# Will this change to a Trainium2 kernel pass its check?

The kernel runs 3 model parts in a row (gte, moonl, ernie) on the 8 cores of one Trainium2 chip. It is written with Tile and Bass and kept as a source tree under src/, which a build step joins into one file. The check builds it, runs it in the instruction-level simulator with the race detector on, and compares the outputs with a reference. The source before the change passes.

## The change

~~~diff
--- a/src/common/warm.py
+++ b/src/common/warm.py
@@ -1,5 +1,5 @@
 from src.common.isa import spread
 def keep(k, n, bank):
-    for _ in range(n):
+    for _ in range(n + 1):
         k.nc.tensor.matmul(k.bank.f32(bank, 512).rearrange("p (x n) -> p x n", x=4), k.c.ones[:], spread(k.c.ones[:], 1, 4), start=True, stop=True)
 
~~~

## Review

The diff adds one more warm-up matmul to each call of keep, written to the f32 view of a bank passed by the caller. Which lines of src/ call keep, and with which counts and banks?

~~~text
$ grep -rnE 'keep\b|warm' src
src/gte/turn.py:3:from src.common import warm
src/gte/turn.py:26:        warm.keep(k, WARM[n], 5)
src/gte/mlp.py:1:from src.common import exchange, mlp, norms, warm
src/gte/mlp.py:22:    warm.keep(k, 6, 1)
src/gte/oproj.py:1:from src.common import exchange, norms, warm
src/gte/oproj.py:13:    warm.keep(k, 6, 5)
src/gte/oproj.py:22:    warm.keep(k, 2, 5)
src/gte/oproj.py:30:    warm.keep(k, 7, 5)
src/moonl/inp.py:1:from src.common import warm
src/moonl/inp.py:21:    warm.keep(k, 5, 7)
src/moonl/oproj.py:1:from src.common import exchange, warm
src/moonl/oproj.py:15:    warm.keep(k, 6, 5)
src/moonl/oproj.py:20:    warm.keep(k, 2, 5)
src/moonl/oproj.py:26:    warm.keep(k, 4, 5)
src/moonl/oproj.py:28:    warm.keep(k, 7, 5)
src/schedule.py:3:from src.common import exchange, warm
src/schedule.py:86:    warm.keep(k, 6, 7)
src/common/warm.py:2:def keep(k, n, bank):
src/common/norms.py:1:from src.common import warm
src/common/norms.py:16:    warm.keep(k, 3, idle)
src/common/norms.py:19:    warm.keep(k, 4, idle)
~~~

The grep listed the callers: banks 1, 5, 7 and a variable idle, with counts 2 to 7 and WARM[n] at src/gte/turn.py line 26. That call takes its count from a table, so what is WARM?

~~~text
$ cat -n src/gte/turn.py | sed -n '1,60p'
1	from src.common.isa import ALU, spread
2	from src.common.stream import landed
3	from src.common import warm
4	from src.gte.loads import ORDER
5	WARM = (2, 2, 1, 0, 0)
6	def place(engine_copy, dst, src, tile):
7	    for part in range(2):
8	        col = (128 * tile - 128 + 64 * part) % 640
9	        out = dst[:, :, col : col + 64].rearrange("p t (r j) -> p t r j", r=8)
10	        last = engine_copy(out, src[:, :, 64 * part : 64 * part + 64].rearrange("p t (j r) -> p t r j", r=8))
11	    return last
12	def x_bank(k, n):
13	    return k.bank.all[:, 1024 * (n % 2) : 1024 * (n % 2) + 1024].rearrange("p (b n) -> p b n", b=2)[:, :, 0:384].rearrange("p b (t n) -> p b t n", t=3)
14	def table_bank(k, j):
15	    return k.bank.bf(2 + j, 640)
16	def pe(k, tiles):
17	    pe, g, s = k.nc.tensor, k.g, k.s
18	    pe.wait_ge(s.boot, 17)
19	    for n in tiles:
20	        landed(k, pe, f"x{ORDER[n]}")
21	        if n >= 2:
22	            pe.wait_ge(s.xt_a if n % 2 else s.xt_d, n // 2)
23	        for t in range(6):
24	            last = pe.matmul(x_bank(k, n)[:, t // 3, t % 3, :], g.x[:, ORDER[n], t::6], k.c.id[:], start=True, stop=True)
25	        last.then_inc(s.xp, 1)
26	        warm.keep(k, WARM[n], 5)
27	def pe_biases(k):
28	    pe, s = k.nc.tensor, k.s
29	    pe.wait_ge(s.par_in, 64)
30	    for part in range(2):
31	        last = pe.transpose(k.bank.bf(4, 2, at=2 * part), k.c.b_rows[:, 128 * part : 128 * part + 128], k.c.id[:2, :2])
32	    last.then_inc(s.csp, 1)
33	def pe_tables(k):
34	    pe, g, s = k.nc.tensor, k.g, k.s
35	    pe.wait_ge(s.xt_a, 2)
36	    pe.wait_ge(s.cs4, 3)
37	    for j in range(2):
38	        for tile in range(5):
39	            last = pe.transpose(table_bank(k, j)[:, 128 * tile : 128 * tile + 128], g.cs4[:, tile, j, :], k.c.id[:])
40	        last.then_inc(s.csp, 1)
41	def pe_own(k):
42	    pe, g, s = k.nc.tensor, k.g, k.s
43	    landed(k, pe, "xo")
44	    pe.wait_ge(s.dg, 8)
45	    for t in range(6):
46	        last = pe.transpose(k.bank.bf(1, 480)[:, 80 * t : 80 * t + 80], g.xo[:, t * 128 : t * 128 + 128], k.c.id[:80, :80])
47	    last.then_inc(s.own, 1)
48	def evacuate(k, engine_copy, engine, n, sem):
49	    engine.wait_ge(k.s.xp, n + 1)
50	    for b in range(2):
51	        last = place(engine_copy, k.g.xT[:, 3 * b : 3 * b + 3], x_bank(k, n)[:, b], ORDER[n])
52	    last.then_inc(sem, 1)
53	def table(k, engine_copy, engine, j, dst):
54	    engine.wait_ge(k.s.csp, j + 2)
55	    for tile in range(5):
56	        last = place(engine_copy, dst[:].unsqueeze(1), table_bank(k, j)[:, 128 * tile : 128 * tile + 128].unsqueeze(1), tile)
57	    last.then_inc(k.s.tab, 1)
58	def dve(k):
59	    nc, c, s = k.nc, k.c, k.s
60	    nc.vector.wait_ge(s.boot, 16)
~~~

WARM is (2, 2, 1, 0, 0), so tiles n=3 and n=4 wrote nothing to bank 5 before and write once now; no wait stands between line 25 and line 26. What order do the tensor-engine calls take around the keep call of src/schedule.py line 86, and where does turn.pe run?

~~~text
$ cat -n src/schedule.py | sed -n '55,134p'
55	def pool(k):
56	    nc, s = k.nc, k.s
57	    consts.pool(k)
58	    g_qkv.pool_fill(k)
59	    g_qkv.pool(k, k.g.wkh, k.g.wk, "wk")
60	    g_turn.pool(k)
61	    g_qkv.pool(k, k.g.wqh, k.g.wq, "wq")
62	    exchange.hello(k)
63	    consts.pool_loads(k)
64	    attention.pool(k, k.ga)
65	    g_attn.pool(k)
66	    g_oproj.pool(k)
67	    m_reorder.pool(k)
68	    g_mlp.pool(k)
69	    m_inp.pool(k)
70	    m_proj.pool(k)
71	    m_lift.pool(k)
72	    g_rows.pool(k)
73	    attention.pool(k, k.ma)
74	    e_mlp.clear(k)
75	    m_attn.pool(k)
76	    m_oproj.pool(k)
77	    m_mlp.pool(k)
78	    m_rows.pool(k)
79	    e_oproj.pool(k)
80	    e_mlp.pool(k)
81	    for sem, sends in ((s.s_mpart, 3), (s.s_y, 1), (s.sent, 7)):
82	        nc.gpsimd.wait_ge(sem, sends * SENT)
83	def pe(k):
84	    k.pid_pe = k.nc.tensor.partition_id()
85	    k.nc.tensor.wait_ge(k.s.ones, 1)
86	    warm.keep(k, 6, 7)
87	    g_turn.pe(k, (0, 1, 2))
88	    g_turn.pe_biases(k)
89	    g_qkv.pe(k, 0)
90	    g_turn.pe(k, (3, 4))
91	    g_turn.pe_tables(k)
92	    g_qkv.pe(k, 1)
93	    g_qkv.pe(k, 2)
94	    g_qkv.pe_values(k)
95	    g_attn.pe(k, k.ga)
96	    g_turn.pe_own(k)
97	    params.pe(k)
98	    g_oproj.pe(k)
99	    g_mlp.pe(k)
100	    m_inp.pe(k)
101	    m_proj.pe(k)
102	    g_rows.pe(k)
103	    e_keys.pe(k)
104	    m_lift.pe(k)
105	    m_attn.pe(k, k.ma)
106	    m_oproj.pe(k)
107	    m_mlp.pe(k)
108	    m_rows.pe(k)
109	    e_qkv.pe(k)
110	    e_attn.pe(k)
111	    e_oproj.pe(k)
112	    e_mlp.pe(k)
113	    e_mlp.finish_pe(k)
114	def act(k):
115	    consts.act_loads(k)
116	    k.nc.scalar.preload_act_table_set("natural_log_exp_and_others")
117	    g_turn.act(k)
118	    g_qkv.act(k)
119	    attention.act(k, k.ga)
120	    g_turn.act_own(k)
121	    g_oproj.act(k)
122	    g_mlp.act(k)
123	    m_inp.act(k)
124	    m_proj.act(k)
125	    e_keys.act(k)
126	    m_lift.act(k)
127	    attention.act(k, k.ma)
128	    m_oproj.act(k)
129	    m_mlp.act(k)
130	    m_rows.act(k)
131	    e_qkv.act(k)
132	    e_attn.act(k)
133	    e_oproj.act(k)
134	    e_mlp.act(k)
~~~

Line 89 runs g_qkv.pe(k, 0) before line 90 runs turn.pe for tiles 3 and 4, whose warm count rises from 0 to 1 on bank 5. Which banks does g_qkv.pe(k, 0) write, and who reads them?

~~~text
$ cat -n src/gte/qkv.py | sed -n '1,80p'
1	from concourse import bass
2	from src.common.isa import ACT, ALU, spread
3	from src.common.stream import landed
4	BANKS = ((4, 5), (6, 7), (0, 1))
5	VBANKS = ((2, (0, 1)), (3, (2, 3)), (4, (4,)))
6	def block_bank(k, b, part):
7	    return k.bank.f32(BANKS[b][part], 320)
8	def v_bank(k, i):
9	    bank, tiles = VBANKS[i]
10	    return k.bank.f32(bank, 192 * len(tiles)).rearrange("p (t n) -> p t n", n=192)
11	def pe(k, b):
12	    pe, g, s = k.nc.tensor, k.g, k.s
13	    mine = k.pid_pe % 2
14	    if b == 0:
15	        pe.wait_ge(s.xt_d, 2)
16	        pe.wait_ge(s.xt_a, 1)
17	        pe.wait_ge(s.wh, 4)
18	        pe.wait_ge(s.par, 1)
19	    elif b == 1:
20	        pe.wait_ge(s.xt_a, 2)
21	        pe.wait_ge(s.xt_d, 3)
22	    else:
23	        pe.wait_ge(s.wh, 8)
24	    cols = bass.ds(mine * 320, 320) if b == 2 else slice(320 * b, 320 * b + 320)
25	    w = g.wqh if b == 2 else g.wkh
26	    for part in range(2):
27	        for t in range(6):
28	            last = pe.matmul(block_bank(k, b, part), w[:, t, part, :], g.xT[:, t, cols], start=t == 0, stop=t == 5)
29	        last.then_inc(s.qk, 1)
30	def pe_values(k):
31	    pe, g, s = k.nc.tensor, k.g, k.s
32	    landed(k, pe, "wv")
33	    landed(k, pe, "bv")
34	    pe.wait_ge(s.tab, 2)
35	    for i, (_, tiles) in enumerate(VBANKS):
36	        if i == 2:
37	            pe.wait_ge(s.raw, 1)
38	        for j, tile in enumerate(tiles):
39	            pe.matmul(v_bank(k, i)[:, j], k.c.ones[0:1, :], g.bv[:], start=True, stop=False)
40	            for t in range(6):
41	                last = pe.matmul(v_bank(k, i)[:, j], g.xT[:, t, tile * 128 : tile * 128 + 128], g.wv[:, t, :], start=False, stop=t == 5)
42	        last.then_inc(s.vp, 1)
43	def act(k):
44	    act, g, s = k.nc.scalar, k.g, k.s
45	    act.wait_ge(s.par, 1)
46	    for b in range(3):
47	        for part in range(2):
48	            act.wait_ge(s.qk, 2 * b + part + 1)
49	            j = 2 * part + (b < 2)
50	            act.activation(g.raw[:, b, part, :], block_bank(k, b, part), ACT.Identity, bias=k.c.qkb[:, j : j + 1]).then_inc(s.raw, 1)
51	    act.wait_ge(s.ones, 2)
52	    for i, (_, tiles) in enumerate(VBANKS):
53	        act.wait_ge(s.vp, i + 1)
54	        act.copy(g.v[:, tiles[0] : tiles[-1] + 1, :, 0:64], v_bank(k, i).rearrange("p t (h d) -> p t h d", h=3)).then_inc(s.vv, 1)
55	def rotate(k, b, out, cols):
56	    dve, g, s = k.nc.vector, k.g, k.s
57	    both = lambda ap: spread(ap, 1, 2)
58	    dve.wait_ge(s.rp, 4 * b)
59	    dve.wait_ge(s.raw, 2 * b + 2)
60	    x = g.raw[:, b]
61	    dve.tensor_tensor(g.t[:, 1][0:64], x[64:128], both(g.sinT[64:128, cols]), op=ALU.mult).then_inc(s.rp, 1)
62	    dve.tensor_tensor(g.t[:, 1][64:128], x[0:64], both(g.sinT[0:64, cols]), op=ALU.mult).then_inc(s.rp, 1)
63	    dve.tensor_tensor(g.t[:, 0], x, both(g.cosT[:, cols]), op=ALU.mult).then_inc(s.rp, 1)
64	    dve.wait_ge(s.rp, 4 * b + 3)
65	    dve.tensor_tensor(out, g.t[:, 0], g.t[:, 1], op=ALU.add).then_inc(s.rp, 1)
66	def dve(k):
67	    dve, g, s = k.nc.vector, k.g, k.s
68	    dve.wait_ge(s.tab, 2)
69	    for b in range(2):
70	        cols = slice(320 * b, 320 * b + 320)
71	        rotate(k, b, g.kk[:, :, cols], cols)
72	    rotate(k, 2, g.q[:], bass.ds(k.pid_dve % 2 * 320, 320))
73	    dve.wait_ge(s.rp, 12)
74	    for j, (out, cols) in enumerate(((slice(0, 320), slice(0, 320)), (slice(320, 384), slice(256, 320)), (slice(384, 640), slice(0, 256)))):
75	        dve.tensor_scalar(g.qm[:, out], g.q[:, 0, cols], k.c.pick[:, min(j, 1) : min(j, 1) + 1], None, op0=ALU.mult).then_inc(s.rp, 1)
76	def pool(k, dst, src, name):
77	    pool, s = k.nc.gpsimd, k.s
78	    rows = dst[:].rearrange("p t b (x h d) -> p t b x h d", x=2, h=2)
79	    cols = src[:].rearrange("p t (h x d) -> p t h x d", h=3, x=2)
80	    landed(k, pool, name)
~~~

Block 0 of g_qkv.pe puts part 1 in bank 5 (lines 4 and 28), and act reads it at line 50 after s.qk reaches 2; turn.pe takes no wait on s.raw. Which work does g_turn.act, called before g_qkv.act, do first, so is that read before or after tile n=3?

~~~text
$ cat -n src/gte/turn.py | sed -n '58,110p'
58	def dve(k):
59	    nc, c, s = k.nc, k.c, k.s
60	    nc.vector.wait_ge(s.boot, 16)
61	    nc.vector.tensor_copy(c.id[:], c.id_f[:]).then_inc(s.boot, 1)
62	    for j in range(2):
63	        for q in range(4):
64	            nc.vector.memset(c.pick[32 * q : 32 * q + 32, j : j + 1], float(q % 2 == j))
65	    for n in (0, 2):
66	        evacuate(k, nc.vector.tensor_copy, nc.vector, n, s.xt_d)
67	    nc.vector.wait_ge(s.csp, 1)
68	    nc.vector.tensor_copy(c.qkb[:], k.bank.bf(4, 4)).then_inc(s.par, 1)
69	    evacuate(k, nc.vector.tensor_copy, nc.vector, 4, s.xt_d)
70	    table(k, nc.vector.tensor_copy, nc.vector, 0, k.g.cosT)
71	def act(k):
72	    nc, s = k.nc, k.s
73	    for n in (1, 3):
74	        evacuate(k, nc.scalar.copy, nc.scalar, n, s.xt_a)
75	    table(k, nc.scalar.copy, nc.scalar, 1, k.g.sinT)
76	def act_own(k):
77	    k.nc.scalar.wait_ge(k.s.own, 1)
78	    k.nc.scalar.copy(k.g.xoT[:].rearrange("p t n -> p (t n)"), k.bank.bf(1, 480)).then_inc(k.s.own, 1)
79	def pool(k):
80	    nc, g, s = k.nc, k.g, k.s
81	    rows = lambda j: g.cs4[:, :, j].rearrange("p t (h d) -> p t h d", h=4)
82	    landed(k, nc.gpsimd, "cos")
83	    nc.gpsimd.tensor_copy(rows(0), spread(g.cs[:, 0], 2, 4)).then_inc(s.cs4, 1)
84	    landed(k, nc.gpsimd, "sin")
85	    nc.gpsimd.tensor_copy(rows(1)[:, :, 0:2], spread(g.cs[:, 1], 2, 2)).then_inc(s.cs4, 1)
86	    nc.gpsimd.tensor_scalar(rows(1)[:, :, 2:4], spread(g.cs[:, 1], 2, 2), -1.0, None, op0=ALU.mult).then_inc(s.cs4, 1)
~~~

The reader of bank 5 at src/gte/qkv.py line 50 signals s.raw, and turn.pe shows no such wait. Where in src/ are s.raw, s.qk and s.xp named, and does any line make the tensor engine wait for s.raw before tiles 3 and 4?

~~~text
$ grep -rnE 's\.(raw|qk|xp)\b|"(raw|qk|xp)"' src
src/gte/turn.py:25:        last.then_inc(s.xp, 1)
src/gte/turn.py:49:    engine.wait_ge(k.s.xp, n + 1)
src/gte/plan.py:13:    ("mix", (P, 3, 192), BF), ("cosT", (P, 640), BF), ("sinT", (P, 640), BF), ("raw", (P, 3, 2, 320), BF), ("q", (P, 2, 320), BF), ("qm", (P, 640), BF), ("kk", (P, 2, 640), BF), ("t", (P, 2, 2, 320), BF),
src/gte/qkv.py:29:        last.then_inc(s.qk, 1)
src/gte/qkv.py:37:            pe.wait_ge(s.raw, 1)
src/gte/qkv.py:48:            act.wait_ge(s.qk, 2 * b + part + 1)
src/gte/qkv.py:50:            act.activation(g.raw[:, b, part, :], block_bank(k, b, part), ACT.Identity, bias=k.c.qkb[:, j : j + 1]).then_inc(s.raw, 1)
src/gte/qkv.py:59:    dve.wait_ge(s.raw, 2 * b + 2)
src/ernie/plan.py:15:    ("esq", (P, 2, 8, 3), BF), ("exg", (P, 2, 8, 3), F32), ("ers", (P, 6), F32), ("eh6", (P, 2, 8, 3), BF), ("qk", (P, 10, 6), F32), ("et", (P, 9, 6), F32), ("eq6", (P, 9, 6), BF),
src/moonl/proj.py:25:    last.then_inc(s.qk, 1)
src/moonl/proj.py:37:    last.then_inc(s.qk, 1)
src/moonl/proj.py:48:    act.wait_ge(s.qk, 8)
src/moonl/proj.py:60:    dve.wait_ge(s.qk, 7)
src/common/consts.py:31:    for j, n in enumerate("qk"):
src/common/sems.py:4:    "boot", "prm", "par_in", "par", "cs4", "wh", "xp", "xt_d", "xt_a", "csp", "tab", "own", "ones", "pcp", "pcd",
src/common/sems.py:5:    "qk", "raw", "rp", "vp", "vv",
~~~

The diff writes through k.bank.f32(bank, 512), and src/gte/qkv.py line 7 reads k.bank.f32 with width 320. Where in src/ are the bank views defined, so that the two byte ranges can be compared?

~~~text
$ grep -rnE 'def (f32|bf)\b|class .*[Bb]ank|k\.bank =|\.bank = ' src
src/common/arena.py:21:class Banks:
src/common/arena.py:24:    def f32(self, bank, cols, rows=(0, P), at=0):
src/common/arena.py:26:    def bf(self, bank, cols, rows=(0, P), at=0):
~~~

The greps place Banks at src/common/arena.py line 21 and name s.raw as a tensor-engine wait at src/gte/qkv.py line 37, after both turn.pe calls. On act, turn.py line 75 waits s.csp 3, given after pe_tables. Do the f32 views share one PSUM tensor?

~~~text
$ cat -n src/common/arena.py | sed -n '1,50p'
1	from types import SimpleNamespace
2	from src.common.isa import BF, F32, P
3	KB = 1024
4	CONST, CONST_END = 16 * KB, 21 * KB
5	LAND, LAND_END = 21 * KB, 58 * KB
6	ACTS, ACTS_END = 58 * KB, 97 * KB
7	W0, W1, W2, W3, END = 97 * KB, 125 * KB, 137 * KB, 171 * KB, 223 * KB + 512
8	BANK = 512
9	def place(nc, plan):
10	    return SimpleNamespace(**{n: nc.alloc_sbuf_tensor_at(n, list(shape), dtype, offset=off) for n, (off, shape, dtype) in plan.items()})
11	def stack(start, end, *items):
12	    plan, at = {}, start
13	    for name, shape, dtype in items:
14	        size = 4 if dtype == F32 else 2
15	        for n in shape[1:]:
16	            size *= n
17	        plan[name] = (at, shape, dtype)
18	        at += (size + 31) // 32 * 32
19	    assert at <= end, (items[0][0], at, end)
20	    return plan
21	class Banks:
22	    def __init__(self, nc):
23	        self.all = nc.alloc_psum_tensor("banks", [P, 8 * BANK], F32)
24	    def f32(self, bank, cols, rows=(0, P), at=0):
25	        return self.all[rows[0]:rows[1], bank * BANK + at : bank * BANK + at + cols]
26	    def bf(self, bank, cols, rows=(0, P), at=0):
27	        return self.all[rows[0]:rows[1], bank * BANK + at // 2 : bank * BANK + (at + cols) // 2].bitcast(BF)
~~~

If block 0 part 1 is overwritten by warm-up sums before act reads it, large keys could reach the softmax. Where does src/common/attention.py compute exponentials, scales and reciprocals, and does it subtract a maximum?

~~~text
$ grep -rnE 'Exp|scale|recip|max|bias|divide' src/common/attention.py
49:                last = act.activation(out, a.bank_t(h, i)[:, cols], ACT.Exp, scale=a.scale)
53:    def maxima(n):
57:        dve.tensor_reduce(a.mx[:rows, n : n + 1], ps, axis=AX.X, op=ALU.max).then_inc(s.rd, 1)
59:        out, mixed, sums, recip = a.normal(h)
61:        dve.reciprocal(recip, sums).then_inc(s.ls, 1)
63:        dve.tensor_tensor(out, mixed, cast(recip, mixed.shape[-1]), op=ALU.mult).then_inc(s.nm, 1)
66:            maxima(n)
69:    for h in range(max(0, len(a.tiles) - 2), len(a.tiles)):
~~~

arena.py lines 23 to 25 put all banks in one PSUM tensor, so bank 5 columns 0 to 319 are a subset of the warm write. The exponential at attention.py line 49 shows a scale and no bias. Can large keys overflow it, or does a maximum enter elsewhere?

~~~text
$ cat -n src/common/attention.py | sed -n '1,72p'
1	from src.common.isa import ACT, ALU, AX, cast
2	def pe(k, a):
3	    pe, s = k.nc.tensor, k.s
4	    def score(n):
5	        if n >= a.slots:
6	            pe.wait_ge(s.rd, a.m0 + n - a.slots + 1)
7	        a.scores(n).then_inc(s.sm, 1)
8	    def mix(n):
9	        h, i = divmod(n, a.t)
10	        if i == 0 and h >= 2:
11	            pe.wait_ge(s.nm, a.h0 + h - 1)
12	        last = a.values(h, i)
13	        if i == a.t - 1:
14	            last.then_inc(s.pv, 1)
15	    for n in a.tiles[0]:
16	        score(n)
17	    last = len(a.tiles) * a.t - 1
18	    for n in range(last + 1):
19	        h, i = divmod(n, a.t)
20	        ahead = a.tiles[h + 1] if h + 1 < len(a.tiles) else ()
21	        if n >= 2:
22	            pe.wait_ge(s.p, a.t0 + n - 1)
23	        if i == 0:
24	            pe.wait_ge(s.dg, a.m0 + a.tiles[h][-1] + 1)
25	        a.scores_t(h, i).then_inc(s.st, 1)
26	        if n >= 2:
27	            mix(n - 2)
28	        if i < len(ahead):
29	            score(ahead[i])
30	    for n in (last - 1, last):
31	        pe.wait_ge(s.p, a.t0 + n + 1)
32	        mix(n)
33	def pool(k, a):
34	    pool, s = k.nc.gpsimd, k.s
35	    for n in range(a.tiles[-1][-1] + 1):
36	        rows = a.bank_m(n).shape[0]
37	        if rows < 128:
38	            pool.wait_ge(s.dg, a.m0 + n)
39	        pool.wait_ge(s.rd, a.m0 + n + 1)
40	        pool.tensor_scalar(a.diag[:rows, n, :rows], k.c.id[:rows, :rows], a.mx[:rows, n : n + 1], -1.0, op0=ALU.mult, op1=ALU.mult).then_inc(s.dg, 1)
41	def act(k, a):
42	    act, s = k.nc.scalar, k.s
43	    for h in range(len(a.tiles)):
44	        if h >= 2:
45	            act.wait_ge(s.pv, a.h0 + h - 1)
46	        for i in range(a.t):
47	            act.wait_ge(s.st, a.t0 + a.t * h + i + 1)
48	            for out, cols in a.weights(h, i):
49	                last = act.activation(out, a.bank_t(h, i)[:, cols], ACT.Exp, scale=a.scale)
50	            last.then_inc(s.p, 1)
51	def dve(k, a):
52	    dve, s = k.nc.vector, k.s
53	    def maxima(n):
54	        ps = a.bank_m(n)
55	        rows = ps.shape[0]
56	        dve.wait_ge(s.sm, a.m0 + n + 1)
57	        dve.tensor_reduce(a.mx[:rows, n : n + 1], ps, axis=AX.X, op=ALU.max).then_inc(s.rd, 1)
58	    def normal(h):
59	        out, mixed, sums, recip = a.normal(h)
60	        dve.wait_ge(s.pv, a.h0 + h + 1)
61	        dve.reciprocal(recip, sums).then_inc(s.ls, 1)
62	        dve.wait_ge(s.ls, a.h0 + h + 1)
63	        dve.tensor_tensor(out, mixed, cast(recip, mixed.shape[-1]), op=ALU.mult).then_inc(s.nm, 1)
64	    for h, tiles in enumerate(a.tiles):
65	        for n in tiles:
66	            maxima(n)
67	        if h >= 2:
68	            normal(h - 2)
69	    for h in range(max(0, len(a.tiles) - 2), len(a.tiles)):
70	        normal(h)
~~~

arena.py shows one shared PSUM tensor; the size of the damage also depends on how scores use both halves of the keys. Which lines of src/gte use g.kk, g.qm or the score scale, and which give norms an idle bank?

~~~text
$ grep -rnE 'kk\b|qm\b|scale|idle|norms\.' src/gte
src/gte/mlp.py:21:    norms.ln_pe(k, 1, 0, g.zb[:], g.sq[:], sums(k, 0), 1)
src/gte/mlp.py:28:    act.preload_act_table_set(norms.TABLES)
src/gte/mlp.py:30:    norms.ln_act(k, 1, 0, g.c[:], g.sq[:], g.rs[:], sums(k, 0), k.c.eps[:, 0:1])
src/gte/mlp.py:38:    norms.ln_dve_sum(k, 1, tiles(k.bank.f32(4, 480)), tiles(g.u[:]), g.zb[:], g.z[:])
src/gte/mlp.py:39:    norms.ln_dve(k, 1, 0, g.z[:], g.c[:], g.xg[:], g.rs[:], sums(k, 0), col(k, "gte_b_m"), (g.y0T[:],))
src/gte/mlp.py:45:    norms.ln_pool(k, 1, 0, g.c[:], g.xg[:], col(k, "gte_g_m"))
src/gte/attn.py:12:        return g.q[:, 1, :] if h == 2 else g.qm[:, 320 * h : 320 * h + 320]
src/gte/attn.py:14:        return g.kk[:, h // 2]
src/gte/attn.py:20:        q = g.qm[:, 128 * n : 128 * n + 128] if n < 5 else g.q[:, 1, 128 * (n - 5) : min(320, 128 * (n - 4))]
src/gte/attn.py:37:                           weights=lambda h, i: weights(g, h, i), scale=SCALE, mx=g.mx, diag=g.diag, normal=normal)
src/gte/plan.py:13:    ("mix", (P, 3, 192), BF), ("cosT", (P, 640), BF), ("sinT", (P, 640), BF), ("raw", (P, 3, 2, 320), BF), ("q", (P, 2, 320), BF), ("qm", (P, 640), BF), ("kk", (P, 2, 640), BF), ("t", (P, 2, 2, 320), BF),
src/gte/qkv.py:71:        rotate(k, b, g.kk[:, :, cols], cols)
src/gte/qkv.py:75:        dve.tensor_scalar(g.qm[:, out], g.q[:, 0, cols], k.c.pick[:, min(j, 1) : min(j, 1) + 1], None, op0=ALU.mult).then_inc(s.rp, 1)
src/gte/oproj.py:29:    norms.ln_pe(k, 0, 0, g.zb[:], g.sq[:], sums(k, 1), 5)
src/gte/oproj.py:43:    norms.ln_act(k, 0, 0, g.c[:], g.sq[:], g.rs[:], sums(k, 1), k.c.eps[:, 0:1])
src/gte/oproj.py:48:    norms.ln_dve_sum(k, 0, out(k), g.xoT[:], g.zb[:], g.z[:])
src/gte/oproj.py:49:    norms.ln_dve(k, 0, 0, g.z[:], g.c[:], g.xg[:], g.rs[:], sums(k, 1), col(k, "gte_b_a"), (g.x1T[:, 0], g.x1[:]))
src/gte/oproj.py:52:    norms.ln_pool(k, 0, 0, g.c[:], g.xg[:], col(k, "gte_g_a"))
~~~

The maxima become negated diagonals at attention.py line 40, and line 49 exponentiates; that the scores add them in PSUM is likely but unread. attn.py line 14 takes g.kk[:, 1] for head 2; src/gte passes banks 1 and 5 to norms.ln_pe. Does the changed kernel show wrong values from the overwritten bank 5?

## Verdict

1. The change adds one matmul of ones to each warm.keep. WARM at src/gte/turn.py line 5 is (2, 2, 1, 0, 0), so tiles 3 and 4 now write bank 5, where they wrote nothing.
2. src/schedule.py lines 89 and 90 run g_qkv.pe(k, 0) before these tiles. Its part 1 puts the first key block in bank 5, columns 0 to 319 (qkv.py lines 4, 7, 28). The warm write covers 512 columns of the same PSUM tensor (arena.py lines 23 to 25).
3. The reader is act at qkv.py line 50. No wait on s.raw stands in turn.pe; the grep shows the tensor engine's wait at qkv.py line 37, later. The zero counts were the guard.
4. Race: before g_qkv.act, act runs turn.act, whose table at turn.py line 75 waits for s.csp 3. pe_biases gives one and pe_tables two, after both tiles. So both warm writes precede the read in order: no race, but certain loss of the block.
5. Act copies 128 plus bias into g.raw[:, 0, 1]; rotation puts it in g.kk[:, 1], read for head 2 at attn.py line 14. The address belongs to the same tensor and is written, so no bad read is likely. Maxima likely keep the exponentials finite.
6. Deadlock: warm.py adds no wait or increment. Other callers had positive counts in the same places, so each repeats an existing write; their readers were not opened and stay open with low weight. Wrong values weigh most.

Forecast: wrong values.

## The check

~~~text
tile_stack_gte_moonl_ernie.py: 43 modules, 1729 lines
Relative error of output 0 in the simulator: 8.687e-01
Relative error of output 1 in the simulator: 9.594e-01
Relative error of output 2 in the simulator: 1.043e+00
E   AssertionError: relative error 8.686559e-01 > 2e-2 in output 0
E   assert 0.8686558539589946 < 0.02
1 failed
~~~

## Finding the cause

The run confirmed wrong values: relative errors of 8.687e-01, 9.594e-01 and 1.043e+00, with no race named. The patch skips the warm call where WARM holds 0, at src/gte/turn.py line 26. Does the check pass once bank 5 keeps block 0 part 1, or does another warm.keep caller still damage a bank?

The check names output 0 with a relative error of 8.687e-01 against 2e-2, and outputs 1 and 2 are off as well; it names no race. src/common/warm.py line 4 now runs n + 1 matmuls, so the zeros in WARM (src/gte/turn.py line 5) give one write to bank 5 after tiles 3 and 4. g_qkv.pe(k, 0) has by then put block 0 part 1 there (src/schedule.py line 89 before line 90, qkv.py line 4). Act reads it at qkv.py line 50 after turn.act, whose table waits for s.csp 3, given by pe_tables after both warm writes. Act therefore takes sums of ones as keys of head 2, and the error runs on into the outputs.

~~~diff
--- a/src/gte/turn.py
+++ b/src/gte/turn.py
@@ -23,7 +23,8 @@
         for t in range(6):
             last = pe.matmul(x_bank(k, n)[:, t // 3, t % 3, :], g.x[:, ORDER[n], t::6], k.c.id[:], start=True, stop=True)
         last.then_inc(s.xp, 1)
-        warm.keep(k, WARM[n], 5)
+        if WARM[n]:
+            warm.keep(k, WARM[n], 5)
 def pe_biases(k):
     pe, s = k.nc.tensor, k.s
     pe.wait_ge(s.par_in, 64)
~~~

Tiles 3 and 4 leave bank 5 alone again, so the first key block reaches act intact, while each call with a positive count keeps its extra matmul. The check likely passes with errors below 2e-2 in the three outputs; the banks of the other callers were not traced, which leaves some doubt.

~~~text
tile_stack_gte_moonl_ernie.py: 43 modules, 1730 lines
Relative error of output 0 in the simulator: 3.685e-03
Relative error of output 1 in the simulator: 6.470e-03
Relative error of output 2 in the simulator: 8.131e-03
1 passed
~~~

## Why

With n + 1 matmuls in src/common/warm.py, the zeros in WARM (src/gte/turn.py line 5) became one write each to bank 5 after tiles 3 and 4. By then g_qkv.pe(k, 0) had put block 0 part 1 in bank 5, and act reads it at src/gte/qkv.py line 50. Act first passes the table of turn.act, which waits for s.csp 3; pe_tables gives that count after both warm writes, so the loss is ordered, and output 0 was off by 8.687e-01. With the call skipped where WARM holds 0, output 0 came to 3.685e-03 and the check passed; the runs do not isolate tile 3 from tile 4. In this kernel the check passed with no warm matmul on bank 5 between the write of block 0 part 1 and act's read, and failed with two.

Read before the verdict: src/gte/turn.py:1-60, src/schedule.py:55-134, src/gte/qkv.py:1-80, src/gte/turn.py:58-110, src/common/arena.py:1-50, src/common/attention.py:1-72.
